# Will this change to a Trainium2 kernel pass its check?

The kernel runs 3 model parts in a row (vith, stable3, phimoe) on the 8 cores of one Trainium2 chip. It is written with Tile and Bass and kept as a source tree under src/, which a build step joins into one file. The check builds it, runs it in the instruction-level simulator with the race detector on, and compares the outputs with a reference. The source before the change passes.

## The change

~~~diff
--- a/src/common/sems.py
+++ b/src/common/sems.py
@@ -13,7 +13,7 @@
     "xo",
     "r_mix", "r_h20", "r_h20b", "r_h21", "r_h22",
     "r_in0", "r_in1", "r_in2", "r_in3", "r_in2b", "r_in3b", "r_m", "r_m2",
-    "r_n1", "r_n2", "r_h", "r_res",
+    "r_n1", "r_n2", "r_h", "r_h1", "r_res",
     "r_y00", "r_y01", "r_y02", "r_y10", "r_y11", "r_y12", "r_y20", "r_y21",
     "t_mix", "t_h20", "t_h2", "t_n", "t_h", "t_y", "t_cr",
     "t_p0", "t_p1", "t_p2", "t_q0", "t_q1", "t_m",
--- a/src/common/stream.py
+++ b/src/common/stream.py
@@ -2,7 +2,7 @@
 from src.stable3 import plan as stable3
 from src.vith import plan as vith
 ORDER = vith.FIRST + vith.SECOND + stable3.SMALL + phimoe.EARLY + vith.W_O + stable3.EARLY + vith.THIRD
-ORDER += phimoe.FIRST + phimoe.MIDDLE + stable3.LATE + phimoe.MIDDLE_B + phimoe.LATE_A0 + phimoe.LATE_B + phimoe.LATE_A1
+ORDER += phimoe.FIRST + phimoe.MIDDLE + stable3.LATE + phimoe.MIDDLE_B + phimoe.LATE_B + phimoe.LATE_A0 + phimoe.LATE_A1
 N = {name: n for n, name in enumerate(ORDER)}
 def load(k, name, dst, src, window=16, eng=None, **how):
     n, eng = N[name], eng or k.sp
--- a/src/phimoe/experts.py
+++ b/src/phimoe/experts.py
@@ -54,14 +54,15 @@
         lo = c * 1024 + u * 512
         yield slot[:, u, :], T.back2[:, i * 128 : i * 128 + 128], T.yx2[:, lo : lo + 512], True, True
 def landed(k, eng, last):
-    for n in range(N[last] - 7, N[last] + 1):
+    for n in range(N[last] - 11, N[last] + 1):
         eng.wait_ge(k.s.ld[n % 16], 16 * (n // 16 + 1))
 def ring(k, q, a, d):
     s = k.s
     return ((k.act, s.a_free, s.a_full, a, k.pa[a % 2]), (k.dve, s.d_free, s.d_full, d, k.pd[d % 2]))[q % 2]
 def gather(k, a, d):
-    s, n = k.s, N["hall"]
-    k.pe.wait_ge(s.ld[n % 16], 16 * (n // 16 + 1))
+    s = k.s
+    for n in (N["hall0"], N["hall1"]):
+        k.pe.wait_ge(s.ld[n % 16], 16 * (n // 16 + 1))
     for q in range(4):
         eng, free, full, n, slot = ring(k, q, a, d)
         k.pe.wait_ge(free, max(n - 1, 0))
--- a/src/phimoe/load.py
+++ b/src/phimoe/load.py
@@ -44,8 +44,9 @@
 def late(k, after_a):
     t, w = k.t, k.ins["phimoe_w_down"]
     k.sp.wait_ge(k.s.a_full, after_a)
-    k.sp.wait_ge(k.s.r_h, PAIR_GAIN)
-    load(k, "hall", t.hall[:], k.hall[:, :, :], window=8)
+    for i, arrived in enumerate((k.s.r_h, k.s.r_h1)):
+        k.sp.wait_ge(arrived, PAIR_GAIN)
+        load(k, f"hall{i}", t.hall[:, i], k.hall[:, i, :], window=8)
     for h in range(2):
         cols = slice(h * 1024, h * 1024 + 1024)
         load(k, f"dn02{h}", t.w_dn_a1[:, 0, cols], w[0, 256:384, cols], window=8)
--- a/src/phimoe/norm.py
+++ b/src/phimoe/norm.py
@@ -1,15 +1,16 @@
 from src.common import norm
 from src.common.exchange import SENT, push
 from src.phimoe.config import ROWS
+def part(k, n, after_a, quarters):
+    k.dve.wait_ge(k.s.a_free, after_a)
+    return norm.part(k, n, k.t.y1[ROWS, :2048], ROWS, 2048, quarters)
 def root(k, n, after_a):
-    for c in range(4):
-        k.dve.wait_ge(k.s.a_free, after_a[c // 2])
-        last = norm.part(k, n, k.t.y1[ROWS, :2048], ROWS, 2048, [c])
-    norm.root(k, n, ROWS, last)
+    norm.root(k, n, ROWS, part(k, n, after_a, range(2, 4)))
 def send(k, n):
     for sem in (k.s.t_p1, k.s.t_p2):
         k.dve.wait_ge(sem, 2 * SENT)
     norm.center(k, n, k.t.y1[ROWS, :2048], ROWS, k.t.h[ROWS, :])
     k.pool.wait_ge(k.s.n_xn, n + 1)
-    push(k, k.hall[:, :, :], k.t.h[ROWS, :], k.s.r_h, k.s.t_h, repeat="R (i p) n -> S (R p) i n", sizes={"i": 2})
+    for i, recv in enumerate((k.s.r_h, k.s.r_h1)):
+        push(k, k.hall[:, i, :], k.t.h[32 + 16 * i : 48 + 16 * i, :], recv, k.s.t_h, repeat="R p n -> S (R p) n")
 
--- a/src/phimoe/plan.py
+++ b/src/phimoe/plan.py
@@ -45,5 +45,5 @@
 MIDDLE_B = [f"up{x}{i}" for i in range(PIECES // 2 - 1, PIECES) for x in range(2)]
 LATE_A0 = ["dn00", "dn01"]
 LATE_B = [f"dn1{j}" for j in range(3)]
-LATE_A1 = ["hall", "dn020", "dn021", "dn03", "dn13"]
+LATE_A1 = ["hall0", "hall1", "dn020", "dn021", "dn03", "dn13"]
 
--- a/src/schedule.py
+++ b/src/schedule.py
@@ -8,7 +8,7 @@
 def settle(k):
     s, pool = k.s, k.pool
     vith_sends = (s.t_mix, 2), (s.t_h20, 1), (s.t_h2, 3), (s.t_n, 2), (s.t_p0, 2), (s.t_p1, 2), (s.t_p2, 2)
-    other_sends = (s.t_q0, 4), (s.t_q1, 4), (s.t_h, 1), (s.t_m, 2), (s.t_y, 10), (s.t_cr, 3), (s.hello, 1)
+    other_sends = (s.t_q0, 4), (s.t_q1, 4), (s.t_h, 2), (s.t_m, 2), (s.t_y, 10), (s.t_cr, 3), (s.hello, 1)
     for sem, n in vith_sends + other_sends:
         pool.wait_ge(sem, SENT * n)
 def store(k, out, src):
--- a/src/stable3/order.py
+++ b/src/stable3/order.py
@@ -7,11 +7,11 @@
 from src.stable3 import attend, finish, out_proj, qkv
 from src.vith import finish as vith_finish
 from src.vith import order as vith_order
-def chunk(k, i, c, a, d, held):
-    if c % 2 == 0:
-        return out_proj.project(k, i, c, a, held), d
-    d = out_proj.project(k, i, c, d, held)
-    out_proj.send(k, i, c // 2, a, d)
+def chunk(k, i, c, a, d, held, ring):
+    n = out_proj.project(k, i, c, (a, d)[ring], held, ring)
+    a, d = (a, n) if ring else (n, d)
+    if c % 2:
+        out_proj.send(k, i, c // 2, a, d)
     return a, d
 def scores(k, i, a, d, cols):
     for b in range(2):
@@ -25,49 +25,45 @@
     u = t + 1
     def also(place, a, d):
         return extra[place](a, d) if place in extra else (a, d)
-    a = qkv.project(k, "qk", t, a)
-    rows = a
-    a = qkv.project(k, "v", t, a)
+    a = rows = qkv.project(k, "qk", t, a)
     qkv.rotate(k, t, rows)
-    d = also("v", a, d)[1]
+    d = qkv.project(k, "v", t, d, by=k.dve)
+    a, d = also("v", a, d)
     qkv.project(k, "qk", u, a + 1, range(5))
     cols = qkv.columns(k, t, a)
     if t == 0:
         warm.table(k, FN.Exp)
     a = rows = qkv.project(k, "qk", u, a + 1, range(5, 10))
     a, d = also("qk", a, d)
+    qkv.rotate(k, u, rows)
     d = scored = scores(k, t, a, d, cols)
     a, d = also("scores", a, d)
-    qkv.project(k, "v", u, a, range(6))
-    qkv.rotate(k, u, rows)
-    d = lifted = attend.lift_tile(k, t, d, scored)
-    a = qkv.project(k, "v", u, a, range(6, 10))
+    a = qkv.project(k, "v", u, a)
     if t == 2:
         phimoe_load.late(k, a)
+    a = cols = qkv.columns(k, u, a)
+    d = lifted = attend.lift_tile(k, t, d, scored)
     a = weighed = weights(k, t, a, lifted)
-    a = cols = qkv.columns(k, u, a)
     a, d = also("weights", a, d)
+    d = attend.row_max(k, u, 0, d, cols)
+    a, d = also("maxima", a, d)
+    d = scored = attend.row_max(k, u, 1, d, cols)
     d = mixed = attend.values(k, t, d, weighed)
-    a, d = also("values", a, d)
-    d = attend.row_max(k, u, 0, d, cols)
+    d = lifted = attend.lift_tile(k, u, d, scored)
     a = flipped = out_proj.flip_mix(k, t, a, mixed)
-    d = scored = attend.row_max(k, u, 1, d, cols)
-    a, d = also("mix", a, d)
-    a, d = chunk(k, t, 0, a, d, flipped)
-    d = lifted = attend.lift_tile(k, u, d, scored)
     if t == 0:
         k.act.wait_ge(k.s.t_p0, 2 * SENT)
-    a, d = chunk(k, t, 1, a, d, flipped)
     a = weighed = weights(k, u, a, lifted)
-    a, d = chunk(k, t, 2, a, d, flipped)
+    for c, ring in enumerate((1, 0, 1)):
+        a, d = chunk(k, t, c, a, d, flipped, ring)
     d = mixed = attend.values(k, u, d, weighed)
-    a, d = chunk(k, t, 3, a, d, flipped)
+    a, d = chunk(k, t, 3, a, d, flipped, 0)
     a = flipped = out_proj.flip_mix(k, u, a, mixed)
     a, d = also("last", a, d)
     for c in range(4):
-        a, d = chunk(k, u, c, a, d, flipped)
-        if t == 0 and c == 0:
-            qkv.order_tokens(k, 1)
+        a, d = chunk(k, u, c, a, d, flipped, c % 2)
+    if t == 0:
+        qkv.order_tokens(k, 1)
     return a, d
 def first(k, a, d, y0):
     def second_rows(a, d):
@@ -79,9 +75,9 @@
     def third_rows(a, d):
         return a, vith_order.fold(k, 2, d)
     phimoe_load.middle_b(k)
-    a, d = pair(k, 0, a, d, v=second_rows, values=second_columns, last=third_rows)
+    a, d = pair(k, 0, a, d, v=second_rows, scores=second_columns, last=third_rows)
+    phimoe_load.late_b(k, d)
     phimoe_load.late_a0(k)
-    phimoe_load.late_b(k, d)
     vith_finish.send_rows(k, y0, (2, 0), d)
     return a, d
 def second(k, a, d, y1):
@@ -89,16 +85,18 @@
     def fold(a, d):
         a = finish.fold_rows(k, len(rows), a)
         rows.append(a)
-        if len(rows) == 2:
+        if len(rows) == 1:
+            phimoe_norm.part(k, 9, a, range(2))
+        else:
             finish.give_credit(k, a)
             phimoe_finish.send_input(k, a)
             finish.send_rows(k, y1, a)
         return a, d
     def norm(a, d):
-        phimoe_norm.root(k, 9, rows)
+        phimoe_norm.root(k, 9, rows[1])
         return a, d
     def send(a, d):
         phimoe_norm.send(k, 9)
         return a, d
-    return pair(k, 2, a, d, qk=fold, scores=fold, weights=norm, values=send)
+    return pair(k, 2, a, d, v=fold, qk=fold, weights=norm, maxima=send)
 
--- a/src/stable3/out_proj.py
+++ b/src/stable3/out_proj.py
@@ -12,9 +12,9 @@
     k.act.wait_ge(s.a_full, a + 1)
     k.act.copy(T.mT3[:, i % 2], out).then_inc(s.a_free, 1)
     return a + 1
-def project(k, i, c, n, after_a):
+def project(k, i, c, n, after_a, ring):
     s, T, pe = k.s, k.t, k.pe
-    eng, free, full, ps = ((k.act, s.a_free, s.a_full, k.pa), (k.dve, s.d_free, s.d_full, k.pd))[c % 2]
+    eng, free, full, ps = ((k.act, s.a_free, s.a_full, k.pa), (k.dve, s.d_free, s.d_full, k.pd))[ring]
     ps, sent = ps[n % 2], (s.t_q0, s.t_q1)[i % 2]
     if c == 0:
         pe.wait_ge(s.a_free, after_a)
--- a/src/stable3/qkv.py
+++ b/src/stable3/qkv.py
@@ -23,13 +23,14 @@
     pool.memset(T.qk3[:, :, :HEADS, 80:82].bitcast(I32), 0)
     pool.memset(T.qk3[:, :, HEADS:, 80:82].bitcast(I32), ONE)
     pool.memset(T.qk3[:, :, :, 82:].bitcast(I32), 0).then_inc(k.s.cst_d, 1)
-def project(k, part, t, n, js=range(KT)):
-    s, T, pe, act = k.s, k.t, k.pe, k.act
-    slot, parts = k.pa[n % 2], {"qk": (0, 1), "v": (2,)}[part]
+def project(k, part, t, n, js=range(KT), by=None):
+    s, T, pe, act = k.s, k.t, k.pe, by or k.act
+    free, full, ring = (s.d_free, s.d_full, k.pd) if by else (s.a_free, s.a_full, k.pa)
+    slot, parts = ring[n % 2], {"qk": (0, 1), "v": (2,)}[part]
     if js[0] == 0:
         pe.wait_ge(s.hn, t + 1)
         pe.wait_ge(s.cb_d, 10)
-        pe.wait_ge(s.a_free, max(n - 1, 0))
+        pe.wait_ge(free, max(n - 1, 0))
     for j in js:
         tokens = T.hn[:, j, t * 128 : t * 128 + 128]
         for u, x in enumerate(parts):
@@ -38,12 +39,12 @@
         return n
     for u, x in enumerate(parts):
         op = pe.matmul(slot[:, u, :320], T.rows4[:], T.row3[:, :, x * 160 : x * 160 + 160], start=False, stop=True)
-    op.then_inc(s.a_full, 1)
+    op.then_inc(full, 1)
     act.wait_ge(s.cst_d, 3)
-    act.wait_ge(s.a_full, n + 1)
+    act.wait_ge(full, n + 1)
     heads = slot[:, : len(parts), :320].rearrange("p s (h e) -> p s h e", e=80)
     if part == "v":
-        act.copy(T.v3[:, t, :, :80], heads[:, 0]).then_inc(s.a_free, 1)
+        (act.tensor_copy if by else act.copy)(T.v3[:, t, :, :80], heads[:, 0]).then_inc(free, 1)
     else:
         act.wait_ge(s.rp, 2 * max(t - 1, 0))
         rot, rest = (x.rearrange("p (s h) e -> p s h e", s=2) for x in (T.rot[:, t % 2], T.qk3[:, t]))
~~~

## Review

The diff reorders pair() in src/stable3/order.py, moves the v projection of row tile t to the DVE ring, and splits the hall push. What do the helpers and the current pair() order in this file look like before the change?

~~~text
$ cat -n src/stable3/order.py | sed -n '1,80p'
1	from src.common import warm
2	from src.common.exchange import SENT
3	from src.common.types import FN
4	from src.phimoe import finish as phimoe_finish
5	from src.phimoe import load as phimoe_load
6	from src.phimoe import norm as phimoe_norm
7	from src.stable3 import attend, finish, out_proj, qkv
8	from src.vith import finish as vith_finish
9	from src.vith import order as vith_order
10	def chunk(k, i, c, a, d, held):
11	    if c % 2 == 0:
12	        return out_proj.project(k, i, c, a, held), d
13	    d = out_proj.project(k, i, c, d, held)
14	    out_proj.send(k, i, c // 2, a, d)
15	    return a, d
16	def scores(k, i, a, d, cols):
17	    for b in range(2):
18	        d = attend.row_max(k, i, b, d, cols)
19	    return d
20	def weights(k, i, a, lifted):
21	    for b in range(2):
22	        a = attend.weights(k, i, b, a, lifted)
23	    return a
24	def pair(k, t, a, d, **extra):
25	    u = t + 1
26	    def also(place, a, d):
27	        return extra[place](a, d) if place in extra else (a, d)
28	    a = qkv.project(k, "qk", t, a)
29	    rows = a
30	    a = qkv.project(k, "v", t, a)
31	    qkv.rotate(k, t, rows)
32	    d = also("v", a, d)[1]
33	    qkv.project(k, "qk", u, a + 1, range(5))
34	    cols = qkv.columns(k, t, a)
35	    if t == 0:
36	        warm.table(k, FN.Exp)
37	    a = rows = qkv.project(k, "qk", u, a + 1, range(5, 10))
38	    a, d = also("qk", a, d)
39	    d = scored = scores(k, t, a, d, cols)
40	    a, d = also("scores", a, d)
41	    qkv.project(k, "v", u, a, range(6))
42	    qkv.rotate(k, u, rows)
43	    d = lifted = attend.lift_tile(k, t, d, scored)
44	    a = qkv.project(k, "v", u, a, range(6, 10))
45	    if t == 2:
46	        phimoe_load.late(k, a)
47	    a = weighed = weights(k, t, a, lifted)
48	    a = cols = qkv.columns(k, u, a)
49	    a, d = also("weights", a, d)
50	    d = mixed = attend.values(k, t, d, weighed)
51	    a, d = also("values", a, d)
52	    d = attend.row_max(k, u, 0, d, cols)
53	    a = flipped = out_proj.flip_mix(k, t, a, mixed)
54	    d = scored = attend.row_max(k, u, 1, d, cols)
55	    a, d = also("mix", a, d)
56	    a, d = chunk(k, t, 0, a, d, flipped)
57	    d = lifted = attend.lift_tile(k, u, d, scored)
58	    if t == 0:
59	        k.act.wait_ge(k.s.t_p0, 2 * SENT)
60	    a, d = chunk(k, t, 1, a, d, flipped)
61	    a = weighed = weights(k, u, a, lifted)
62	    a, d = chunk(k, t, 2, a, d, flipped)
63	    d = mixed = attend.values(k, u, d, weighed)
64	    a, d = chunk(k, t, 3, a, d, flipped)
65	    a = flipped = out_proj.flip_mix(k, u, a, mixed)
66	    a, d = also("last", a, d)
67	    for c in range(4):
68	        a, d = chunk(k, u, c, a, d, flipped)
69	        if t == 0 and c == 0:
70	            qkv.order_tokens(k, 1)
71	    return a, d
72	def first(k, a, d, y0):
73	    def second_rows(a, d):
74	        d = vith_order.fold(k, 1, d)
75	        vith_finish.norm_group(k, 8, 1, d)
76	        return a, d
77	    def second_columns(a, d):
78	        return a, vith_finish.flip_group(k, 8, 1, d)
79	    def third_rows(a, d):
80	        return a, vith_order.fold(k, 2, d)
~~~

The old order alternates chunk c by parity, sends after odd c, and calls qkv.order_tokens after chunk 0 of tile 1. The new code calls out_proj.project with a ring argument. Which tiles, waits and counts do flip_mix, project and send in out_proj.py use, and do they assume chunk parity?

~~~text
$ cat -n src/stable3/out_proj.py | sed -n '1,60p'
1	from src.common.exchange import GAIN, SENT, scatter_tile
2	from src.common.flip import blocks
3	from src.common.stream import N
4	def flip_mix(k, i, a, after_d):
5	    s, T, pe = k.s, k.t, k.pe
6	    out = blocks(k.pa[a % 2], 3, 128)
7	    pe.wait_ge(s.d_free, after_d)
8	    pe.wait_ge(s.a_free, max(a - 1, 0))
9	    for j in range(3):
10	        op = pe.transpose(out[:, j, :], T.mix3[:, i, j * 128 : j * 128 + 128], T.eye[:])
11	    op.then_inc(s.a_full, 1)
12	    k.act.wait_ge(s.a_full, a + 1)
13	    k.act.copy(T.mT3[:, i % 2], out).then_inc(s.a_free, 1)
14	    return a + 1
15	def project(k, i, c, n, after_a):
16	    s, T, pe = k.s, k.t, k.pe
17	    eng, free, full, ps = ((k.act, s.a_free, s.a_full, k.pa), (k.dve, s.d_free, s.d_full, k.pd))[c % 2]
18	    ps, sent = ps[n % 2], (s.t_q0, s.t_q1)[i % 2]
19	    if c == 0:
20	        pe.wait_ge(s.a_free, after_a)
21	        pe.wait_ge(s.cst, 5)
22	        for w in ("w_o30", "w_o31", "w_o32"):
23	            pe.wait_ge(s.ld[N[w] % 16], 16 * (N[w] // 16 + 1))
24	    pe.wait_ge(free, max(n - 1, 0))
25	    for u in range(2):
26	        lo = c * 640 + u * 320
27	        for j in range(3):
28	            op = pe.matmul(ps[:, u, :320], T.mT3[:, i % 2, j, :], T.w_o3[:, j, lo : lo + 320], start=j == 0, stop=j == 2)
29	    op.then_inc(full, 1)
30	    eng.wait_ge(full, n + 1)
31	    if i >= 2:
32	        eng.wait_ge(sent, 2 * SENT)
33	    out = T.part3[:, i % 2, c * 640 : c * 640 + 640].rearrange("p (u n) -> p u n", u=2)
34	    (eng.copy if eng is k.act else eng.tensor_copy)(out, ps[:, :, :320]).then_inc(free, 1)
35	    return n + 1
36	def arrived(k, i):
37	    s = k.s
38	    return ((s.r_in2, s.r_in3), (s.r_in2b, s.r_in3b))[i % 2]
39	def send(k, i, h, after_a, after_d):
40	    s, T = k.s, k.t
41	    cols = slice(h * 1280, h * 1280 + 1280)
42	    if i == 1 and h == 1:
43	        k.pool.wait_ge(s.hn, 4)
44	    if i == 2 and h == 0:
45	        k.pool.wait_ge(s.cr2, GAIN)
46	    k.pool.wait_ge(s.a_free, after_a)
47	    k.pool.wait_ge(s.d_free, after_d)
48	    scatter_tile(k, T.inbox3[:, i % 2, cols], T.part3[:, i % 2, cols], arrived(k, i)[h], (s.t_q0, s.t_q1)[i % 2])
~~~

The project lines key the engine by parity and wait on free at n-1, so ring replaces parity. Send at lines 42-43 of out_proj.py makes pool wait for s.hn at 4 before the second send of tile 1, and the diff now emits qkv.order_tokens(k, 1) after that send. On which engine does order_tokens run, does it raise s.hn, and what does project in qkv.py hold?

~~~text
$ cat -n src/stable3/qkv.py | sed -n '1,80p'
1	from src.common.exchange import GAIN
2	from src.common.flip import blocks
3	from src.common.stream import N
4	from src.common.types import I32, ONE, OP
5	from src.stable3.config import HEADS, KT
6	def order_tokens(k, g):
7	    s, T = k.s, k.t
8	    k.pool.wait_ge((s.r_n1, s.r_n2)[g], GAIN)
9	    for t in range(2 * g, 2 * g + 2):
10	        src = T.alln[:, g, :, :, t % 2 * 16 : t % 2 * 16 + 16].rearrange("p r j q -> p j r q")
11	        k.pool.tensor_copy(T.hn[:, :, t * 128 : t * 128 + 128].rearrange("p j (r q) -> p j r q", r=8), src).then_inc(s.hn, 1)
12	def prepare(k, after_a):
13	    T, pool = k.t, k.pool
14	    pool.memset(T.mix3[:, :, 320:], 0.0)
15	    for n in ("cos", "sin"):
16	        pool.wait_ge(k.s.ld[N[n] % 16], 16 * (N[n] // 16 + 1))
17	    for h in range(2):
18	        half = slice(h * 10, h * 10 + 10)
19	        pool.tensor_copy(T.cs[:, :, half], T.angles[:, 0])
20	        pool.tensor_scalar(T.sn[:, :, half], T.angles[:, 1], 2.0 * h - 1.0, None, OP.mult)
21	    pool.wait_ge(k.s.a_full, after_a)
22	    pool.memset(T.v3[:, :, :, 80:81], 1.0)
23	    pool.memset(T.qk3[:, :, :HEADS, 80:82].bitcast(I32), 0)
24	    pool.memset(T.qk3[:, :, HEADS:, 80:82].bitcast(I32), ONE)
25	    pool.memset(T.qk3[:, :, :, 82:].bitcast(I32), 0).then_inc(k.s.cst_d, 1)
26	def project(k, part, t, n, js=range(KT)):
27	    s, T, pe, act = k.s, k.t, k.pe, k.act
28	    slot, parts = k.pa[n % 2], {"qk": (0, 1), "v": (2,)}[part]
29	    if js[0] == 0:
30	        pe.wait_ge(s.hn, t + 1)
31	        pe.wait_ge(s.cb_d, 10)
32	        pe.wait_ge(s.a_free, max(n - 1, 0))
33	    for j in js:
34	        tokens = T.hn[:, j, t * 128 : t * 128 + 128]
35	        for u, x in enumerate(parts):
36	            pe.matmul(slot[:, u, :320], tokens, T.w3[:, j, x], start=j == 0, stop=False)
37	    if js[-1] < KT - 1:
38	        return n
39	    for u, x in enumerate(parts):
40	        op = pe.matmul(slot[:, u, :320], T.rows4[:], T.row3[:, :, x * 160 : x * 160 + 160], start=False, stop=True)
41	    op.then_inc(s.a_full, 1)
42	    act.wait_ge(s.cst_d, 3)
43	    act.wait_ge(s.a_full, n + 1)
44	    heads = slot[:, : len(parts), :320].rearrange("p s (h e) -> p s h e", e=80)
45	    if part == "v":
46	        act.copy(T.v3[:, t, :, :80], heads[:, 0]).then_inc(s.a_free, 1)
47	    else:
48	        act.wait_ge(s.rp, 2 * max(t - 1, 0))
49	        rot, rest = (x.rearrange("p (s h) e -> p s h e", s=2) for x in (T.rot[:, t % 2], T.qk3[:, t]))
50	        act.copy(rot, heads[:, :, :, :20])
51	        act.copy(rest[:, :, :, 20:80], heads[:, :, :, 20:]).then_inc(s.a_free, 1)
52	    return n + 1
53	def rotate(k, t, after_a):
54	    s, T, dve = k.s, k.t, k.dve
55	    cs, sn = (x[:, t, :].unsqueeze(1).to_broadcast([128, 8, 20]) for x in (T.cs, T.sn))
56	    rot, turn = T.rot[:, t % 2], T.turn
57	    dve.wait_ge(s.cst_d, 3)
58	    dve.wait_ge(s.a_free, after_a)
59	    dve.wait_ge(s.rp, 2 * t)
60	    dve.tensor_tensor(turn[:, 0], rot, cs, OP.mult)
61	    dve.tensor_tensor(turn[:, 1, :, :10], rot[:, :, 10:], sn[:, :, :10], OP.mult)
62	    dve.tensor_tensor(turn[:, 1, :, 10:], rot[:, :, :10], sn[:, :, 10:], OP.mult).then_inc(s.rp, 1)
63	    dve.wait_ge(s.rp, 2 * t + 1)
64	    dve.tensor_tensor(T.qk3[:, t, :, :20], turn[:, 0], turn[:, 1], OP.add).then_inc(s.rp, 1)
65	def columns(k, t, a):
66	    s, T = k.s, k.t
67	    out = blocks(k.pa[a % 2], 8, 128)
68	    k.pe.wait_ge(s.rp, 2 * t + 2)
69	    k.pe.wait_ge(s.a_free, max(a - 1, 0))
70	    for i in range(8):
71	        op = k.pe.transpose(out[:, i, :], T.qk3[:, t, i, :], T.eye[:])
72	    op.then_inc(s.a_full, 1)
73	    k.act.wait_ge(s.a_full, a + 1)
74	    k.act.copy(T.qkT3[:, :, t * 128 : t * 128 + 128], out).then_inc(s.a_free, 1)
75	    return a + 1
~~~

Lines 6-11 of qkv.py run order_tokens on pool and raise s.hn once per row tile, so the second group's tokens likely sit behind pool's own wait for s.hn at 4 in send. Which lines in all of src/ raise or wait on s.hn, call order_tokens, or call out_proj.send?

~~~text
$ grep -rnE 's\.hn\b|"hn"|order_tokens|out_proj\.|getattr|then_inc\(sem|hn_?done' src
src/stable3/order.py:12:        return out_proj.project(k, i, c, a, held), d
src/stable3/order.py:13:    d = out_proj.project(k, i, c, d, held)
src/stable3/order.py:14:    out_proj.send(k, i, c // 2, a, d)
src/stable3/order.py:53:    a = flipped = out_proj.flip_mix(k, t, a, mixed)
src/stable3/order.py:65:    a = flipped = out_proj.flip_mix(k, u, a, mixed)
src/stable3/order.py:70:            qkv.order_tokens(k, 1)
src/stable3/plan.py:12:    "hn": (200576, (128, 10, 512), BF, 4, 7),
src/stable3/out_proj.py:43:        k.pool.wait_ge(s.hn, 4)
src/stable3/qkv.py:6:def order_tokens(k, g):
src/stable3/qkv.py:11:        k.pool.tensor_copy(T.hn[:, :, t * 128 : t * 128 + 128].rearrange("p j (r q) -> p j r q", r=8), src).then_inc(s.hn, 1)
src/stable3/qkv.py:30:        pe.wait_ge(s.hn, t + 1)
src/common/sections.py:23:    return [getattr(k.t, n)[:] for n in TILES[name]] + [p[:] for p in k.pa + k.pd] + pair
src/common/sems.py:11:    "hn",
src/vith/order.py:82:    out_proj.add_bias(k)
src/vith/order.py:110:                out_proj.send_mix(k, 0, d)
src/vith/order.py:124:    out_proj.send_mix(k, 1, d)
src/vith/order.py:128:    a, d = out_proj.flip_mix(k, a, d)
src/vith/order.py:132:        d = out_proj.project(k, cols, d, *after)
src/vith/order.py:193:    qkv3.order_tokens(k, 0)
src/vith/load.py:42:        load(k, n, getattr(t, n)[:], I[f"vith_{n}"][:].partition_broadcast(96))
src/vith/prep.py:21:    op.then_inc(sem, 1)
src/phimoe/load.py:34:    k.sp.wait_ge(k.s.hn, 4)
src/build.py:6:module's names by string (globals(), getattr on a module), assignments to another module's names.
src/build.py:52:            if ours and (n not in self.tree.body or getattr(n, "level", 0)):
src/build.py:85:        at = f"{path_of(self.name)}:{getattr(n, 'lineno', 0)}"
src/build.py:116:            outer = [*a.defaults, *filter(None, a.kw_defaults), *getattr(n, "decorator_list", ())]
src/build.py:117:            outer += [x for x in (*(y.annotation for y in args), getattr(n, "returns", None)) if x]
~~~

The grep printed qkv.py:11 as the line that raises s.hn, order.py:70 and vith/order.py:193 as the callers of order_tokens, and waits at out_proj.py:43, qkv.py:30 and phimoe/load.py:34. Whether pool keeps emission order stays to be seen; sections.py, from the grep, lists tiles and banks. Does it turn these calls into instructions on an engine?

~~~text
$ cat -n src/common/sections.py | sed -n '1,60p'
1	TILES = {
2	    "vith": (
3	        "eye low lowT one_row sel sel2 cols colf eps st mv rcp upper one_all zero b_qkv row_qkv bcol_a hT xn w_raw w_qkv xs qk v "
4	        "qkT P w_o w_up w_down own b_o b_down xo got mix mT h2 h2T x1 all2 h2r hid0 hid1 part0 part1 part2 inbox y0 n1 nT row3 "
5	        "bcol rows4 angles raw3 w3 tmp3 alln hn w_o3 gates gates_f chosen chosen_b count route pick pick_g place_b slot places gates_all "
6	        "chosen_all w_gate0 w_gate1 w_gate1b w_upm cs sn qk3 v3 mix3 "
7	    ).split(),
8	    "first": (
9	        "eye low lowT sel eps st mv rcp x1 inbox y0 n1 nT row3 rows4 w3 alln hn w_o3 w_upm cs sn P3a0 P3a1 P3b0 P3b1 part3 "
10	        "qkT3 qk3 v3 mix3 inbox3 mT3 rot turn w_dn_a0 w_dn_b "
11	    ).split(),
12	    "second": (
13	        "eye low lowT sel eps st mv rcp y0 row3 rows4 w3 hn w_o3 cs sn P3a0 P3a1 P3b0 P3b1 part3 y1 qkT3 qk3 v3 mix3 inbox3 "
14	        "mT3 rot turn w_dn_a1 h hall res "
15	    ).split(),
16	    "third": (
17	        "eye sel colf y0 slot places seats pick w_gate0 w_gate1 w_gate1b w_upm inbox3 w_dn_b w_dn_a0 w_dn_a1 hall y1b hid_rows sg hid4 hxT yx backs "
18	        "res inbox4 y2 "
19	    ).split(),
20	}
21	def tiles(k, name):
22	    pair = [k.hall[:, :, :]] if name == "second" else []
23	    return [getattr(k.t, n)[:] for n in TILES[name]] + [p[:] for p in k.pa + k.pd] + pair
24	def marked(k, name, mark):
25	    k.pe.sem_inc(mark, 1)
26	    return {(mark, 1): tiles(k, name)}
27	def finished(k, name, a, d):
28	    return {use: tiles(k, name) for use in ((k.s.a_full, a), (k.s.a_free, a), (k.s.d_full, d), (k.s.d_free, d))}
~~~

The diff's settle hunk lies in src/schedule.py, the place where the kernel is assembled. Does this file define pool, and in which order does it call pair's callers first and second?

~~~text
$ cat -n src/schedule.py | sed -n '1,70p'
1	from src.common.exchange import SENT, TO_FIRST
2	from src.common.sections import finished, marked
3	from src.common.types import BF
4	from src.phimoe import further
5	from src.phimoe import order as phimoe
6	from src.stable3 import order as stable3
7	from src.vith import order as vith
8	def settle(k):
9	    s, pool = k.s, k.pool
10	    vith_sends = (s.t_mix, 2), (s.t_h20, 1), (s.t_h2, 3), (s.t_n, 2), (s.t_p0, 2), (s.t_p1, 2), (s.t_p2, 2)
11	    other_sends = (s.t_q0, 4), (s.t_q1, 4), (s.t_h, 1), (s.t_m, 2), (s.t_y, 10), (s.t_cr, 3), (s.hello, 1)
12	    for sem, n in vith_sends + other_sends:
13	        pool.wait_ge(sem, SENT * n)
14	def store(k, out, src):
15	    k.nc.sync.dma_start(out=out, in_=src, cond=k.pid == 0)
16	def store_rows(k, out, rows, c):
17	    store(k, *(x.rearrange("(a b c) n -> b a (c n)", b=16, c=c) for x in (out, rows[:, :])))
18	def store_group(k, out, u, rows, c):
19	    store_rows(k, out[256 * u : 256 * u + 256, :], rows, c)
20	    k.tc.no_sync_barrier()
21	def run(k):
22	    tc, nc, s, outs = k.tc, k.nc, k.s, k.outs
23	    y0 = [nc.dram_tensor(f"y0_{u}", [256, 1280], BF) for u in range(3)]
24	    y1 = [nc.dram_tensor(f"y1_{g}", [n, 2560], BF) for g, n in enumerate((256, 128, 128))]
25	    k.hall = nc.dram_tensor("hall_pair", [128, 2, 2048], BF, addr_space="Shared")
26	    y2 = [nc.dram_tensor(f"y2_{h}", [256, 1024], BF) for h in range(2)]
27	    done = {(s.r_y01, TO_FIRST): [y0[1][:, :]]}
28	    with tc.tile_critical(name="vith", done=done):
29	        a, d = vith.front(k)
30	        a, d = vith.attention(k, a, d)
31	        a, d = vith.owner(k, a, d)
32	        a, d = vith.mlp_groups(k, a, d, y0)
33	        done |= marked(k, "vith", s.mark_v)
34	    store_group(k, outs[0], 1, y0[1], 4)
35	    done = {(s.r_y00, TO_FIRST): [y0[0][:, :]], (s.r_y02, TO_FIRST): [y0[2][:, :]]}
36	    with tc.tile_critical(name="first", done=done):
37	        a, d = stable3.first(k, a, d, y0)
38	        done |= marked(k, "first", s.mark_f)
39	    for u in (2, 0):
40	        store_group(k, outs[0], u, y0[u], 4)
41	    done = {(s.r_y10, TO_FIRST): [y1[0][:, :]]}
42	    with tc.tile_critical(name="second", done=done):
43	        a, d = stable3.second(k, a, d, y1[0])
44	        done |= marked(k, "second", s.mark_s)
45	    store_group(k, outs[1], 0, y1[0], 2)
46	    done = {(s.r_y20, TO_FIRST): [y2[0][:, :]], (s.r_y21, TO_FIRST): [y2[1][:, :]]}
47	    done |= {(s.r_y11, TO_FIRST): [y1[1][:, :]], (s.r_y12, TO_FIRST): [y1[2][:, :]]}
48	    done |= {(s.t_m, 2 * SENT): [y1[1][:, :]]}
49	    with tc.tile_critical(name="third", done=done):
50	        a, d = phimoe.first_pass(k, a, d, y1[1:])
51	        a, d = phimoe.output(k, a, d, y2)
52	        settle(k)
53	        done |= finished(k, "third", a, d)
54	    for i in range(2):
55	        store_rows(k, outs[1][256 + 128 * i : 384 + 128 * i, :], y1[1 + i], 2)
56	    halves = [outs[2][:, 1024 * h : 1024 * h + 1024] for h in range(2)]
57	    for h in range(2):
58	        store(k, halves[h][:, :128].rearrange("(i p) n -> p i n", i=2), k.t.y2[:, h])
59	    for h in range(2):
60	        store(k, halves[h][:, 128:], y2[h][:, 128:])
61	    (count,) = nc.values_load_multi_w_load_instructions(
62	        k.t.count[0:1, 0:1], min_val=0, max_val=256, skip_runtime_bounds_check_because="a count of 256 tokens", bass_reorder=False
63	    )[1]
64	    further.passes(k, count, y2, outs[2])
65	    k.close.close()
~~~

Sections.py lists tiles, banks and semaphore values per section and defines no queue; schedule.py lines 36-37 show stable3.first inside a tile_critical section and do not define pool. Whether instructions in such a section stay in emission order on an engine decides the hazard of pool's s.hn wait. What do the docs say of tile_critical and order?

~~~text
$ grep -rnE 'tile_critical|program order|in order|issue order|in-order' docs
(library or docs, not printed)
~~~

Which lines bind k.pool, k.act and k.dve, and which lines name t_q0, t_q1, r_h or cst_d?

~~~text
$ grep -rnE 'self\.pool|k\.pool =|pool=|nc\.gpsimd|\bcst_d\b|\bt_q[01]\b|\br_h\b|alln\[|\.alln' src
src/stable3/out_proj.py:18:    ps, sent = ps[n % 2], (s.t_q0, s.t_q1)[i % 2]
src/stable3/out_proj.py:48:    scatter_tile(k, T.inbox3[:, i % 2, cols], T.part3[:, i % 2, cols], arrived(k, i)[h], (s.t_q0, s.t_q1)[i % 2])
src/stable3/qkv.py:10:        src = T.alln[:, g, :, :, t % 2 * 16 : t % 2 * 16 + 16].rearrange("p r j q -> p j r q")
src/stable3/qkv.py:25:    pool.memset(T.qk3[:, :, :, 82:].bitcast(I32), 0).then_inc(k.s.cst_d, 1)
src/stable3/qkv.py:42:    act.wait_ge(s.cst_d, 3)
src/stable3/qkv.py:57:    dve.wait_ge(s.cst_d, 3)
src/schedule.py:11:    other_sends = (s.t_q0, 4), (s.t_q1, 4), (s.t_h, 1), (s.t_m, 2), (s.t_y, 10), (s.t_cr, 3), (s.hello, 1)
src/common/warm.py:3:    k.pe.wait_ge(k.s.cst_d, 1)
src/common/warm.py:11:    k.act.wait_ge(k.s.cst_d, 1)
src/common/consts.py:41:    dve.memset(t.v[:, :, :, 80:81], 1.0).then_inc(s.cst_d, 1)
src/common/consts.py:45:    dve.wait_ge(s.cst_d, 1)
src/common/consts.py:52:    op.then_inc(s.cst_d, 1)
src/common/sems.py:5:    "cst", "cst_d",
src/common/sems.py:16:    "r_n1", "r_n2", "r_h", "r_res",
src/common/sems.py:19:    "t_p0", "t_p1", "t_p2", "t_q0", "t_q1", "t_m",
src/common/kernel.py:8:    k.pe, k.act, k.dve, k.pool, k.sp = nc.tensor, nc.scalar, nc.vector, nc.gpsimd, nc.sync
src/vith/finish.py:10:    k.pe.wait_ge(s.cst_d, 2)
src/vith/finish.py:42:    push(k, T.alln[:, g], T.nT[:, g], (s.r_n1, s.r_n2)[g], s.t_n, repeat="R p j n -> S p R j n")
src/phimoe/norm.py:14:    push(k, k.hall[:, :, :], k.t.h[ROWS, :], k.s.r_h, k.s.t_h, repeat="R (i p) n -> S (R p) i n", sizes={"i": 2})
src/phimoe/load.py:39:    for sem in (k.s.t_p1, k.s.t_p2, k.s.t_q1):
src/phimoe/load.py:47:    k.sp.wait_ge(k.s.r_h, PAIR_GAIN)
~~~

Kernel.py line 8 binds k.pool to one handle, nc.gpsimd; 02-tile.md says that the body of a critical section is raw Bass, whose instructions Tile does not make wait for one another, and 02-psum.md says GpSimd's queue is strictly first in, first out. The reordered loads and the split hall stay open; load.py:34-47, from the greps, holds waits placed before them. What does each of those loads wait for?

~~~text
$ cat -n src/phimoe/load.py | sed -n '1,60p'
1	import concourse.bass as bass
2	from src.common.exchange import GAIN, PAIR_GAIN, SENT
3	from src.common.stream import load
4	from src.phimoe import experts
5	from src.phimoe.config import PIECES
6	from src.phimoe.plan import FIRST, MIDDLE, MIDDLE_B
7	from src.vith.load import column
8	def early(k):
9	    column(k, "g_p", k.ins["phimoe_g_m"])
10	    column(k, "b_p", k.ins["phimoe_b_m"])
11	    gates = k.ins["phimoe_gates"].rearrange("(i p) x -> p i x", p=128)
12	    load(k, "gates", k.t.gates[:], gates[:, :, bass.ds(k.pid * 2, 2)])
13	    load(k, "gates_all", k.t.gates_all[:], gates)
14	def piece(k, n, x, i, window):
15	    T, m = k.t, 16 // PIECES
16	    w = k.ins[f"phimoe_w_{n}"][x].rearrange("(p j) n -> p j n", p=128)[:, m * i : m * i + m]
17	    load(k, f"{n}{x}{i}", experts.block(k, n, x, slice(m * i, m * i + m)), w, window=window)
18	def first(k, after_d):
19	    k.sp.wait_ge(k.s.d_full, after_d)
20	    k.sp.wait_ge(k.s.r_h22, GAIN)
21	    for name in FIRST:
22	        piece(k, "gate", int(name[4]), int(name[5]), 4)
23	def middle(k, after_a):
24	    k.sp.wait_ge(k.s.a_free, after_a)
25	    k.sp.wait_ge(k.s.cb_d, 10)
26	    k.sp.wait_ge(k.s.r_in0, 2 * GAIN)
27	    for name in MIDDLE:
28	        piece(k, name[:-2], int(name[-2]), int(name[-1]), 5)
29	def middle_b(k):
30	    k.sp.wait_ge(k.s.r_n1, GAIN)
31	    for name in MIDDLE_B:
32	        piece(k, "up", int(name[2]), int(name[3]), 5)
33	def late_a0(k):
34	    k.sp.wait_ge(k.s.hn, 4)
35	    for j in range(2):
36	        load(k, f"dn0{j}", k.t.w_dn_a0[:, j], k.ins["phimoe_w_down"][0, j * 128 : j * 128 + 128, :], window=4)
37	def late_b(k, after_d):
38	    t, w = k.t, k.ins["phimoe_w_down"]
39	    for sem in (k.s.t_p1, k.s.t_p2, k.s.t_q1):
40	        k.sp.wait_ge(sem, 2 * SENT)
41	    k.sp.wait_ge(k.s.d_full, after_d)
42	    for j in range(3):
43	        load(k, f"dn1{j}", t.w_dn_b[:, j], w[1, j * 128 : j * 128 + 128, :], window=4)
44	def late(k, after_a):
45	    t, w = k.t, k.ins["phimoe_w_down"]
46	    k.sp.wait_ge(k.s.a_full, after_a)
47	    k.sp.wait_ge(k.s.r_h, PAIR_GAIN)
48	    load(k, "hall", t.hall[:], k.hall[:, :, :], window=8)
49	    for h in range(2):
50	        cols = slice(h * 1024, h * 1024 + 1024)
51	        load(k, f"dn02{h}", t.w_dn_a1[:, 0, cols], w[0, 256:384, cols], window=8)
52	    for x in range(2):
53	        load(k, f"dn{x}3", t.w_dn_a1[64 * x : 64 * x + 64, 1], w[x, 384:, :], window=8)
54	    experts.landed(k, k.sp, "dn13")
~~~

The last grep printed the push to alln at vith/finish.py:42, which raises r_n1 or r_n2, the counter that order_tokens waits for. Whose stream carries that push, and could it stand behind pool's wait?

~~~text
$ cat -n src/vith/finish.py | sed -n '1,60p'
1	from src.common import norm
2	from src.common.exchange import GAIN, credit, push, to_first
3	from src.common.flip import blocks, flip
4	from src.common.fold import fold
5	from src.vith.config import GROUPS
6	def fold_group(k, g, d):
7	    s, T = k.s, k.t
8	    u = GROUPS[g]
9	    rows = slice(32 * u, 32 * u + 32)
10	    k.pe.wait_ge(s.cst_d, 2)
11	    k.dve.wait_ge(s.xo, 2)
12	    add, out = (lambda c, x=x: x[rows, 320 * c : 320 * c + 320] for x in (T.x1, T.y0))
13	    sel = T.sel if g else T.sel2
14	    return fold(k, d, T.inbox[:, 1 - g % 2], 0, 320, (s.r_in0, s.r_in1)[g % 2], 2 * GAIN * (g // 2 + 1), add, out, sel)
15	def give_credit(k, g, after_d):
16	    k.pool.wait_ge(k.s.d_free, after_d)
17	    if g == 0:
18	        credit(k, k.s.cr0)
19	def send_rows(k, y0, us, after_d):
20	    k.pool.wait_ge(k.s.d_free, after_d)
21	    for rank, send in to_first(k):
22	        for u in us:
23	            dst = y0[u][:, :].rearrange("(i r p) n -> r i p n", r=8, p=16)
24	            send(dst[rank], k.t.y0[32 * u : 32 * u + 32, :], (k.s.r_y00, k.s.r_y01, k.s.r_y02)[u], k.s.t_y)
25	def norm_group(k, n, g, after_d):
26	    u = GROUPS[g]
27	    rows = slice(32 * u, 32 * u + 32)
28	    k.dve.wait_ge(k.s.d_free, after_d)
29	    x, out = k.t.y0[rows, :], k.t.n1[rows, :]
30	    norm.root(k, n, rows, norm.whole(k, n, x, rows), 3)
31	    norm.center(k, n, x, rows, out)
32	def flip_group(k, n, g, d):
33	    s, T, u = k.s, k.t, GROUPS[g]
34	    rows = slice(32 * u, 32 * u + 32)
35	    out = blocks(k.pd[d % 2], 10, 32)
36	    k.pe.wait_ge(s.n_xn, n + 1)
37	    k.pe.wait_ge(s.d_free, max(d - 1, 0))
38	    flip(k, out, T.n1[:], rows, range(10), 10).then_inc(s.d_full, 1)
39	    k.dve.wait_ge(s.d_full, d + 1)
40	    k.dve.tensor_copy(T.nT[:, g], out).then_inc(s.d_free, 1)
41	    k.pool.wait_ge(s.d_free, d + 1)
42	    push(k, T.alln[:, g], T.nT[:, g], (s.r_n1, s.r_n2)[g], s.t_n, repeat="R p j n -> S p R j n")
43	    return d + 1
~~~

The alln push is one side; the counters and gains of the exchange and the places of v3, hall and the down weights are among the other hazards. Which lines define push, scatter_tile and the gains, and which plan lines place these tiles?

~~~text
$ grep -rnE 'def push|def scatter_tile|PAIR_GAIN|GAIN =|SENT =|"(v3|hall|h|w_dn_b|w_dn_a0|w_dn_a1|alln|qkT3|P3a0|P3b0|part3|mT3)":' src
src/stable3/plan.py:11:    "alln": (190336, (128, 2, 8, 10, 32), BF, 4, 6),
src/stable3/plan.py:14:    "P3a0": (162816, (128, 2, 384), BF, 5, 7),
src/stable3/plan.py:16:    "P3b0": (56576, (128, 2, 512), BF, 5, 7),
src/stable3/plan.py:18:    "qkT3": (133120, (128, 8, 512), BF, 5, 7),
src/stable3/plan.py:20:    "v3": (149504, (128, 4, 4, 81), BF, 5, 7),
src/stable3/plan.py:21:    "part3": (152576, (128, 2, 2560), BF, 6, 7),
src/stable3/plan.py:26:    "mT3": (175616, (128, 2, 3, 128), BF, 5, 7),
src/common/exchange.py:3:GAIN = 16
src/common/exchange.py:4:PAIR_GAIN = 32
src/common/exchange.py:5:SENT = 16
src/common/exchange.py:9:def push(k, dst, src, recv, sent, **pattern):
src/common/exchange.py:11:def scatter_tile(k, inbox, part, recv, sent):
src/phimoe/plan.py:22:    "w_dn_b": (62720, (128, 3, 2048), BF, 7, 8),
src/phimoe/plan.py:23:    "w_dn_a0": (190336, (128, 2, 2048), BF, 7, 8),
src/phimoe/plan.py:24:    "w_dn_a1": (39936, (128, 2, 2048), BF, 8, 8),
src/phimoe/plan.py:25:    "h": (58624, (64, 2048), BF, 7, 7),
src/phimoe/plan.py:26:    "hall": (31744, (128, 2, 2048), BF, 8, 8),
src/phimoe/load.py:2:from src.common.exchange import GAIN, PAIR_GAIN, SENT
src/phimoe/load.py:47:    k.sp.wait_ge(k.s.r_h, PAIR_GAIN)
~~~

Finish.py:42 pushes alln after pool's wait at line 41; the diff emits that push through second_columns at place scores, before the sends of tile 1. Load.py:34, 39-40 and 47 hold SP's waits for hn, t_q1 and r_h. The plans showed w_dn_a0 starting at 190336, as alln does. Does the changed kernel hang on pool's wait for s.hn?

## Verdict

1. The change moves qkv.order_tokens(k, 1) from after chunk 0 of row tile 1 to after all four chunks, swaps rings, reorders late_b and late_a0, and splits hall.
2. Before: order.py:67-70 emitted order_tokens(k, 1) on pool ahead of the sends of tile 1. It raised s.hn from 2 to 4 (qkv.py:9-11, two copies per call). The second send's wait for s.hn at 4 (out_proj.py:42-43) was then met.
3. Now chunk 3 of tile 1 emits send(i=1, h=1) first, so pool waits for s.hn at 4 before reaching order_tokens. The grep over src/ shows qkv.py:11 as the line that raises s.hn, called at vith/order.py:193 (group 0) and order.py:70. Group 0 gives 2; the missing 2 stand behind the wait on the same pool queue (kernel.py:8). The critical section is raw Bass and GpSimd is first in, first out, so nothing moves them forward. This fires: deadlock.
4. Consequences: late_b waits for t_q1 at two sends (load.py:39-40), and late_a0 for s.hn at 4 (load.py:34); both stall as well. PE's qk projection of tile 2 waits for s.hn at 3 (qkv.py:30).
5. Still open: the hall split's counts (r_h, r_h1), the DVE v copy and the ring counts. They were not fully traced; the hall split lies after the hang and weighs less.

Forecast: deadlock.

## The check

~~~text
tile_stack_vith_stable3_phimoe.py: 45 modules, 1927 lines
E   concourse.bass_interp.DeadlockException: Deadlock detected!
Core 7 deadlocked waiting for Sem163 (t_q1), sem=16 is_ge 32 in I-4383
Core 7 deadlocked waiting for Sem123 (hn), sem=2 is_ge 4 in I-4374
Core 7 deadlocked waiting for Sem101 (a_full), sem=84 is_ge 85 in I-7378
Core 7 deadlocked waiting for Sem123 (hn), sem=2 is_ge 3 in I-7352
Core 7 deadlocked waiting for Sem102 (a_free), sem=84 is_ge 85 in I-7383
(cores stuck: [0, 1, 2, 3, 4, 5, 6, 7]; every core's waits and its program are in check.log)
1 failed
~~~

## Finding the cause

The run hung: pool waits for hn at 4 with hn at 2, and SP waits for t_q1 at 32 with 16, as the trace said. Order.py now holds the changed pair(). How do the lines around the loop over chunks and the callers stand, and which line should the call to order_tokens follow?

~~~text
$ cat -n src/stable3/order.py | sed -n '22,101p'
22	        a = attend.weights(k, i, b, a, lifted)
23	    return a
24	def pair(k, t, a, d, **extra):
25	    u = t + 1
26	    def also(place, a, d):
27	        return extra[place](a, d) if place in extra else (a, d)
28	    a = rows = qkv.project(k, "qk", t, a)
29	    qkv.rotate(k, t, rows)
30	    d = qkv.project(k, "v", t, d, by=k.dve)
31	    a, d = also("v", a, d)
32	    qkv.project(k, "qk", u, a + 1, range(5))
33	    cols = qkv.columns(k, t, a)
34	    if t == 0:
35	        warm.table(k, FN.Exp)
36	    a = rows = qkv.project(k, "qk", u, a + 1, range(5, 10))
37	    a, d = also("qk", a, d)
38	    qkv.rotate(k, u, rows)
39	    d = scored = scores(k, t, a, d, cols)
40	    a, d = also("scores", a, d)
41	    a = qkv.project(k, "v", u, a)
42	    if t == 2:
43	        phimoe_load.late(k, a)
44	    a = cols = qkv.columns(k, u, a)
45	    d = lifted = attend.lift_tile(k, t, d, scored)
46	    a = weighed = weights(k, t, a, lifted)
47	    a, d = also("weights", a, d)
48	    d = attend.row_max(k, u, 0, d, cols)
49	    a, d = also("maxima", a, d)
50	    d = scored = attend.row_max(k, u, 1, d, cols)
51	    d = mixed = attend.values(k, t, d, weighed)
52	    d = lifted = attend.lift_tile(k, u, d, scored)
53	    a = flipped = out_proj.flip_mix(k, t, a, mixed)
54	    if t == 0:
55	        k.act.wait_ge(k.s.t_p0, 2 * SENT)
56	    a = weighed = weights(k, u, a, lifted)
57	    for c, ring in enumerate((1, 0, 1)):
58	        a, d = chunk(k, t, c, a, d, flipped, ring)
59	    d = mixed = attend.values(k, u, d, weighed)
60	    a, d = chunk(k, t, 3, a, d, flipped, 0)
61	    a = flipped = out_proj.flip_mix(k, u, a, mixed)
62	    a, d = also("last", a, d)
63	    for c in range(4):
64	        a, d = chunk(k, u, c, a, d, flipped, c % 2)
65	    if t == 0:
66	        qkv.order_tokens(k, 1)
67	    return a, d
68	def first(k, a, d, y0):
69	    def second_rows(a, d):
70	        d = vith_order.fold(k, 1, d)
71	        vith_finish.norm_group(k, 8, 1, d)
72	        return a, d
73	    def second_columns(a, d):
74	        return a, vith_finish.flip_group(k, 8, 1, d)
75	    def third_rows(a, d):
76	        return a, vith_order.fold(k, 2, d)
77	    phimoe_load.middle_b(k)
78	    a, d = pair(k, 0, a, d, v=second_rows, scores=second_columns, last=third_rows)
79	    phimoe_load.late_b(k, d)
80	    phimoe_load.late_a0(k)
81	    vith_finish.send_rows(k, y0, (2, 0), d)
82	    return a, d
83	def second(k, a, d, y1):
84	    rows = []
85	    def fold(a, d):
86	        a = finish.fold_rows(k, len(rows), a)
87	        rows.append(a)
88	        if len(rows) == 1:
89	            phimoe_norm.part(k, 9, a, range(2))
90	        else:
91	            finish.give_credit(k, a)
92	            phimoe_finish.send_input(k, a)
93	            finish.send_rows(k, y1, a)
94	        return a, d
95	    def norm(a, d):
96	        phimoe_norm.root(k, 9, rows[1])
97	        return a, d
98	    def send(a, d):
99	        phimoe_norm.send(k, 9)
100	        return a, d
101	    return pair(k, 2, a, d, v=fold, qk=fold, weights=norm, maxima=send)
~~~

The hang names hn and t_q1; sections.py listed both alln and inbox3 for the section first, and the plan placed w_dn_a0 over alln. Why send waits for hn at 4 decides whether that wait must stay. Where do inbox3, alln, hn, turn and the other stable3 tiles lie in plan.py?

~~~text
$ grep -rnE '"[A-Za-z0-9_]+": \([0-9]+, ' src/stable3/plan.py
3:    "row3": (9856, (128, 2, 480), BF, 2, 7),
4:    "bcol": (11776, (128, 20, 32), BF, 0, 2),
5:    "cs": (15616, (128, 4, 20), BF, 0, 7),
6:    "sn": (15776, (128, 4, 20), BF, 0, 7),
7:    "angles": (15936, (128, 2, 4, 10), BF, 0, 7),
8:    "raw3": (101376, (128, 3, 2, 10, 320), BF, 0, 3),
9:    "w3": (31744, (128, 10, 3, 320), BF, 2, 7),
10:    "tmp3": (195456, (128, 2, 960), F32, 2, 3),
11:    "alln": (190336, (128, 2, 8, 10, 32), BF, 4, 6),
12:    "hn": (200576, (128, 10, 512), BF, 4, 7),
13:    "w_o3": (16384, (128, 3, 2560), BF, 5, 7),
14:    "P3a0": (162816, (128, 2, 384), BF, 5, 7),
15:    "P3a1": (55040, (128, 2, 384), BF, 5, 7),
16:    "P3b0": (56576, (128, 2, 512), BF, 5, 7),
17:    "P3b1": (186496, (128, 2, 512), BF, 6, 7),
18:    "qkT3": (133120, (128, 8, 512), BF, 5, 7),
19:    "qk3": (141312, (128, 4, 8, 128), BF, 5, 7),
20:    "v3": (149504, (128, 4, 4, 81), BF, 5, 7),
21:    "part3": (152576, (128, 2, 2560), BF, 6, 7),
22:    "y1": (178816, (64, 2560), BF, 7, 9),
23:    "y1b": (20480, (128, 2, 2, 320), BF, 8, 9),
24:    "mix3": (4768, (128, 4, 384), BF, 4, 7),
25:    "inbox3": (165376, (128, 2, 2560), BF, 5, 9),
26:    "mT3": (175616, (128, 2, 3, 128), BF, 5, 7),
27:    "rot": (210816, (128, 2, 8, 20), F32, 5, 7),
28:    "turn": (2848, (128, 2, 8, 20), F32, 5, 7),
~~~

Besides the hang, the split push of hall rests on the gains in exchange.py, which the grep placed at lines 3-5 with push at line 9. How many increments does one push or one scatter give to the receiver's and the sender's semaphore?

~~~text
$ cat -n src/common/exchange.py | sed -n '1,40p'
1	from concourse.replica_groups import get_cc_xor_peer_info
2	from src.common.types import ALL
3	GAIN = 16
4	PAIR_GAIN = 32
5	SENT = 16
6	TO_FIRST = 96
7	def hello(k):
8	    k.pool.remote_sem_update_broadcast(k.s.hello, k.s.t_cr, bir_kernel_barrier=ALL)
9	def push(k, dst, src, recv, sent, **pattern):
10	    k.pool.remote_dma_broadcast_einops(dst, src, recv, sent, **pattern)
11	def scatter_tile(k, inbox, part, recv, sent):
12	    push(k, inbox, part, recv, sent, rearrange="R (S p) n -> S (R p) n")
13	def credit(k, sem):
14	    k.pool.remote_sem_update_broadcast(sem, k.s.t_cr)
15	def to_first(k):
16	    for arm in k.pool.switch_core_id():
17	        rank = arm.logical % 8
18	        peer = get_cc_xor_peer_info(arm.logical, rank, node_id_4=arm.node_id_4)
19	        def send(dst, src, recv, sent, own=True, quarter=None):
20	            mask = peer.peer_dma_mask
21	            engines = mask.bit_count() if rank or own else 0
22	            if quarter is not None:
23	                bits = [e for e in range(16) if mask >> e & 1][quarter * engines // 4 : (quarter + 1) * engines // 4]
24	                mask = sum(1 << e for e in bits)
25	            if engines:
26	                k.pool.remote_dma(dst, src, recv, sent, peer.peer_pid, peer.peer_routing_id, mask)
27	            if quarter in (None, 3):
28	                if engines < SENT:
29	                    k.pool.sem_inc(sent, SENT - engines)
30	                if rank or not own:
31	                    k.pool.sem_inc(recv, TO_FIRST if rank else SENT)
32	        yield rank, send
~~~

Order.py:65-66 stands after the loop whose c == 3 pass emits send(1, 1); plan.py places inbox3 at 165376 and alln at 190336, and exchange.py sets SENT to 16. The new order puts row_max of tile u before values of tile t. Do attend's row_max, lift_tile, weights and values share tiles between the two row tiles without a wait?

~~~text
$ cat -n src/stable3/attend.py | sed -n '1,75p'
1	from src.common.flip import blocks
2	from src.common.softmax import exp_scores, lift, multiply, neg_max, weigh
3	from src.common.types import AX
4	from src.stable3.config import HEADS
5	def tile(x, h, i):
6	    return x[:, h, i * 128 : i * 128 + 128]
7	def weights_of(k, i, b):
8	    T = k.t
9	    return ((T.P3a0, T.P3a1), (T.P3b0, T.P3b1))[i % 2][b]
10	def row_max(k, i, b, d, after_a):
11	    T, ps, n = k.t, k.pd[d % 2], (i + 1) * 128
12	    k.pe.wait_ge(k.s.a_free, after_a)
13	    pieces = []
14	    for x in range(2):
15	        h = 2 * b + x
16	        pieces.append((ps[:, x, :n], tile(T.qkT3, h, i), T.qkT3[:, HEADS + h, :n], True, False))
17	        pieces.append((ps[:, x, n - 128 : n], T.eye[:], T.low[:], False, True))
18	    return neg_max(k, d, pieces, ps[:, :, :n], T.qk3[:, i, 2 * b : 2 * b + 2, 80], AX.X)
19	def lift_tile(k, i, d, scored):
20	    T, flat = k.t, blocks(k.pd[d % 2], 4, 128)
21	    return lift(k, d, max(scored, d - 1), flat, [T.qk3[:, i, h, :] for h in range(HEADS)], flat, T.qkT3[:, :HEADS, i * 128 : i * 128 + 128])
22	def weights(k, i, b, a, after_d):
23	    T, ps, n = k.t, k.pa[a % 2], (i + 1) * 128
24	    k.pe.wait_ge(k.s.d_free, after_d)
25	    pieces = []
26	    for x in range(2):
27	        h = 2 * b + x
28	        for j in range(i + 1):
29	            pieces.append((ps[:, x, j * 128 : j * 128 + 128], tile(T.qkT3, HEADS + h, j), tile(T.qkT3, h, i), True, j < i))
30	        pieces.append((ps[:, x, n - 128 : n], T.eye[:], T.lowT[:], False, True))
31	    return exp_scores(k, a, pieces, [(weights_of(k, i, b)[:, :, :n], ps[:, :, :n])])
32	def values(k, i, d, after_a):
33	    s, T, pe = k.s, k.t, k.pe
34	    sums = k.pd[d % 2][:, 0, :324].rearrange("p (h e) -> p h e", e=81)
35	    pe.wait_ge(s.a_free, after_a)
36	    pe.wait_ge(s.d_free, max(d - 1, 0))
37	    pieces = [(sums[:, h, :], tile(weights_of(k, i, h // 2), h % 2, j), T.v3[:, j, h, :], j == 0, j == i) for h in range(HEADS) for j in range(i + 1)]
38	    multiply(k, pieces).then_inc(s.d_full, 1)
39	    return weigh(k, d, 4 + i, sums, 4, T.mix3[:, i, :320].rearrange("p (h e) -> p h e", e=80))
~~~

The diff issues the first two quarters of the norm of y1 right after the first fold and leaves the other two to root, by norm.part in src/common/norm.py, called in phimoe/norm.py. Which counter does part raise or wait for, and does a first call with quarters 0 and 1 leave a second call with 2 and 3 well counted?

~~~text
$ cat -n src/common/norm.py | sed -n '1,60p'
1	from src.common.types import EPS, OP
2	def part(k, n, x, rows, width, quarters):
3	    w = width // 4
4	    for i in quarters:
5	        op = k.dve.bn_stats(k.t.st[rows, n % 3, i, :], x[:, i * w : (i + 1) * w])
6	    return op
7	def whole(k, n, x, rows):
8	    for i, cols in enumerate((slice(0, 512), slice(512, 1024), slice(1024, 1280))):
9	        op = k.dve.bn_stats(k.t.st[rows, n % 3, i, :], x[:, cols])
10	    return op
11	def root(k, n, rows, last, pieces=4):
12	    s, dve = k.s, k.dve
13	    st, mv = k.t.st[rows, n % 3, :pieces], k.t.mv[rows, n % 3]
14	    last.then_inc(s.n_st, 1)
15	    dve.wait_ge(s.n_st, n + 1)
16	    dve.bn_aggr(mv[:, 0:2], st[:]).then_inc(s.n_ag, 1)
17	    k.pool.wait_ge(s.n_ag, n + 1)
18	    mv = k.t.mv[:, n % 3]
19	    k.pool.tensor_tensor(mv[:, 3:4], mv[:, 1:2], k.t.eps[:, 0:1], OP.add).then_inc(s.n_sd, 1)
20	    k.pool.wait_ge(s.n_sd, n + 1)
21	    k.pool.tensor_tensor(mv[:, 2:3], mv[:, 3:4], k.t.eps[:, 1:2], OP.pow).then_inc(s.n_rs, 1)
22	def center(k, n, x, rows, out):
23	    mv = k.t.mv[rows, n % 3]
24	    k.dve.wait_ge(k.s.n_rs, n + 1)
25	    k.dve.tensor_scalar(out, x, mv[:, 0:1], mv[:, 2:3], OP.subtract, OP.mult).then_inc(k.s.n_xn, 1)
~~~

Part3 lies at 152576 and P3b1 at 186496 from phase 6, and the chunks of tile 0 now begin on DVE. Which vith tiles lie over those bytes until then, and which lines place them?

~~~text
$ grep -rnE '"(part[0-2]|inbox|x1|h2r|all2|mT|w_down|hid[01]|got|y0|n1|nT|own|xo)": \(' src/vith
src/vith/plan.py:17:    "w_down": (152576, (128, 5, 1280), BF, 0, 4),
src/vith/plan.py:18:    "own": (165376, (96, 1280), BF, 0, 2),
src/vith/plan.py:21:    "xo": (190336, (96, 1280), F32, 1, 2),
src/vith/plan.py:22:    "got": (167936, (96, 8, 160), BF, 1, 2),
src/vith/plan.py:24:    "mT": (172416, (128, 10, 96), BF, 2, 2),
src/vith/plan.py:27:    "x1": (178816, (96, 1280), F32, 2, 6),
src/vith/plan.py:28:    "all2": (16384, (128, 3, 8, 10, 2, 16), BF, 2, 4),
src/vith/plan.py:29:    "h2r": (183936, (128, 2, 1280), BF, 2, 3),
src/vith/plan.py:30:    "hid0": (50944, (128, 5, 256), BF, 3, 4),
src/vith/plan.py:31:    "hid1": (53504, (128, 5, 256), BF, 3, 4),
src/vith/plan.py:32:    "part0": (56064, (128, 1280), BF, 3, 4),
src/vith/plan.py:33:    "part1": (58624, (128, 1280), BF, 3, 6),
src/vith/plan.py:34:    "part2": (61184, (128, 1280), BF, 3, 6),
src/vith/plan.py:35:    "inbox": (64256, (128, 2, 2, 1280), BF, 3, 6),
src/vith/plan.py:36:    "y0": (183936, (96, 1280), BF, 4, 8),
src/vith/plan.py:37:    "n1": (186496, (96, 1280), BF, 4, 5),
src/vith/plan.py:38:    "nT": (189056, (128, 2, 10, 32), BF, 3, 6),
~~~

The function part (norm.py:2-6) writes statistics per quarter, and root raises n_st once (line 14); attend.py selects P3a or P3b by row tile parity and values waits for both rings; vith/plan.py printed which tiles lie there before. Those lines showed no second hang. Does calling order_tokens after chunk 0 again cure the hang?

The check names, for core 7, hn at 2 against 4 and t_q1 at 16 against 32. Order.py:65-66, moved by the change behind the loop at lines 63-64, emits qkv.order_tokens(k, 1) after chunk 3 of row tile 1. That chunk calls out_proj.send(1, 1), and out_proj.py:42-43 makes pool wait there for hn at 4. The two increments that take hn from 2 to 4 come from qkv.py:11, on pool itself, later in its queue, so pool waits for its own later copies. With the second send unstarted, t_q1 stays at 16 and late_b's wait (load.py:39-40) stays unmet; the wait for hn at 3 matches PE's qk projection of tile 2 (qkv.py:31). The order before the change called order_tokens after chunk 0, ahead of both sends of tile 1.

~~~diff
--- a/src/stable3/order.py
+++ b/src/stable3/order.py
@@ -62,8 +62,8 @@
     a, d = also("last", a, d)
     for c in range(4):
         a, d = chunk(k, u, c, a, d, flipped, c % 2)
-    if t == 0:
-        qkv.order_tokens(k, 1)
+        if t == 0 and c == 0:
+            qkv.order_tokens(k, 1)
     return a, d
 def first(k, a, d, y0):
     def second_rows(a, d):
~~~

The check likely passes: pool copies the second group's tokens before both sends of tile 1, hn reaches 4, t_q1 reaches 32, and the new rings, the load order and the split hall stay in place. A fault in the hall split, whose consumers were not all read, remains possible.

~~~text
tile_stack_vith_stable3_phimoe.py: 45 modules, 1927 lines
Relative error of output 0 in the simulator: 3.502e-03
Relative error of output 1 in the simulator: 5.018e-03
Relative error of output 2 in the simulator: 6.048e-03
1 passed
~~~

## Why

In src/stable3/order.py the change moved qkv.order_tokens(k, 1) behind the loop over the four chunks of row tile 1. Chunk 3 of that loop calls out_proj.send(1, 1), where out_proj.py:43 makes pool wait for hn at 4. The increments that take hn from 2 to 4 come from the copies at qkv.py:11, also issued on pool and now later in its program. The run stopped with hn at 2 against 4 and t_q1 at 16 against 32. Moving that call back to after chunk 0, with the rest of the change kept, gave "1 passed", so the runs isolate its place as the cause.

In these runs, the kernel hung where pool's wait for hn at 4 preceded pool's own copies that raise hn to 4, and passed where those copies came first.

Read before the verdict: src/stable3/order.py:1-80, src/stable3/out_proj.py:1-60, src/stable3/qkv.py:1-80, src/common/sections.py:1-60, src/schedule.py:1-70, src/phimoe/load.py:1-60, src/vith/finish.py:1-60.
